# Will this change to a Trainium2 kernel pass its check?

The kernel runs 3 model parts in a row (gptneo, difft, gpt2xl) on the 8 cores of one Trainium2 chip. It is written with Tile and Bass and kept as a source tree under src/, which a build step joins into one file. The check builds it, runs it in the instruction-level simulator with the race detector on, and compares the outputs with a reference. The source before the change passes.

## The change

~~~diff
--- a/src/common/arena.py
+++ b/src/common/arena.py
@@ -22,18 +22,23 @@
         bisect.insort(placed, (at, at + size, born, dies))
         out[name] = at
     return out, max((p[1] for p in placed), default=0)
-def pack(rows, limit=0, tries=400):
-    rng = random.Random(1)
-    names = sorted(rows, key=lambda n: (-(rows[n][2] - rows[n][1] + 1) * rows[n][0], n))
-    best = place(rows, names)
-    for _ in range(tries):
-        if best[1] <= limit:
-            break
-        got = place(rows, names)
-        best = got if got[1] < best[1] else best
-        top = max(names, key=lambda n: got[0][n] + rows[n][0])
-        at = names.index(top)
-        names.insert(rng.randrange(at) if at else 0, names.pop(at))
+def pack(rows, limit=0, seeds=8, tries=1500):
+    best = None
+    for seed in range(1, seeds + 1):
+        rng = random.Random(seed)
+        names = sorted(rows, key=lambda n: ((rows[n][1] - rows[n][2]) * rng.uniform(0.7, 1.3), n))
+        now = place(rows, names)
+        for i in range(tries):
+            best = now if best is None or now[1] < best[1] else best
+            if best[1] <= limit:
+                return best
+            name = rng.choice([n for n in names if now[0][n] + rows[n][0] >= now[1] - BANK])
+            at = names.index(name)
+            trial = names[:at] + names[at + 1 :]
+            trial.insert(rng.randrange(at + 1), name)
+            then = place(rows, trial)
+            if then[1] <= now[1] + 3000 * (1 - i / tries) * rng.random():
+                names, now = trial, then
     return best
 def spans(order):
     first, last = {"start": -1, "end": len(order)}, {"start": -1, "end": len(order)}
--- a/src/common/ctx.py
+++ b/src/common/ctx.py
@@ -1,5 +1,4 @@
 from src.common.world import ACT, ALU
-LAST = {}
 class Ctx:
     def __init__(self, tc, ins, outs, arena):
         self.tc, self.nc, self.ins, self.outs, self.arena = tc, tc.nc, ins, outs, arena
@@ -22,5 +21,5 @@
         return nc.vector.tensor_scalar(out=out, in0=in_, scalar1=scale, scalar2=bias, op0=ALU.mult, op1=ALU.add)
 def chain(nc, out, pairs, first=True, last=True):
     for i, (lhsT, rhs) in enumerate(pairs):
-        LAST["pe"] = nc.tensor.matmul(out, lhsT=lhsT, rhs=rhs, start=first and i == 0, stop=last and i == len(pairs) - 1)
+        nc.tensor.matmul(out, lhsT=lhsT, rhs=rhs, start=first and i == 0, stop=last and i == len(pairs) - 1)
 
--- a/src/common/rows.py
+++ b/src/common/rows.py
@@ -17,5 +17,5 @@
     whole = nc.dram_tensor(f"{chunk.name}_whole", [chunk.tokens, width], BF16)
     rows_to_root(k, whole[:, :], rows, stream, chunk.blocks)
     yield
-    nc.sync.dma_start(out=out[chunk.span, :], in_=whole[:, :])
+    nc.sync.dma_start(out=out[chunk.span, :], in_=whole[:, :], max_dma_last_dim=2048)
 
--- a/src/common/stream.py
+++ b/src/common/stream.py
@@ -1,7 +1,6 @@
-from concourse import mybir
-from src.common.ctx import LAST
 RING = 16
-DESCRIPTOR = 1024
+DEPTH = 3
+ROW = 1024
 class Weight:
     def __init__(self, tiles, each):
         self.tiles, self.each = tiles, each
@@ -14,45 +13,53 @@
 class Ring:
     def __init__(self, tc, name, count=RING):
         self.tc, self.sems, self.turn = tc, [tc.alloc_semaphore(f"{name}{i}") for i in range(count)], 0
-    def send(self, tiles, transfers, cap=DESCRIPTOR, after=None):
+    def send(self, tiles, transfers, depth=DEPTH):
         sem = self.sems[self.turn % len(self.sems)]
         self.turn += 1
-        with self.tc.tile_critical(done={(sem, 16 * len(transfers)): tiles}) as section:
-            for engine, out, src in transfers:
-                engine.dma_start(out=out, in_=src, max_dma_last_dim=cap).then_inc(sem, 16)
-        if after is not None:
-            wait = mybir.DependencyInfo(mybir.DependencyClass.Sync, mybir.DependencyReason.DATA)
-            self.tc.add_manual_dep(section, after.ins.name, wait, reason="a load that starts no earlier, to leave the DMA engines to the exchanges")
+        with self.tc.tile_critical(done={(sem, 16 * len(transfers)): tiles}):
+            for i, (engine, out, src) in enumerate(transfers):
+                if i >= depth:
+                    engine.wait_ge(sem, 16 * (i - depth + 1))
+                engine.dma_start(out=out, in_=src).then_inc(sem, 16)
 class Stream:
     def __init__(self, k):
         self.k, self.lists, self.ring, self.weights = k, {}, Ring(k.tc, "load"), {}
-    def add(self, name, *sources, turned=False, cap=DESCRIPTOR):
-        self.lists[name] = sources, turned, cap
+    def add(self, name, *sources, turned=False):
+        self.lists[name] = sources, turned
     def issue(self, name):
         nc, a = self.k.nc, self.k.arena
         tiles, at, each = [], 0, None
-        sources, turned, cap = self.lists.pop(name)
+        sources, turned = self.lists.pop(name)
         while f"{name}.{len(tiles)}" in a.table:
             piece = f"{name}.{len(tiles)}"
             tile, (p, kt, _) = a.new(piece), a.table[piece][0]
             each = each or kt
             transfers, col = [], 0
             for src in sources:
-                cols = slice(col, col + src.shape[1])
-                col = cols.stop
+                wide = src.shape[1]
                 if turned:
-                    transfers.append((nc.sync, tile[:, :, cols], src.rearrange("(p k) c -> p k c", p=p)[:, at : at + kt, :]))
-                    continue
-                full = min(kt, src.shape[0] // p - at)
-                step = full if src.shape[1] * 2 <= DESCRIPTOR else 1
-                for i in range(0, full, step or 1):
-                    rows = src[(at + i) * p : (at + i + step) * p, :]
-                    transfers.append((nc.sync, tile[:, i : i + step, cols], rows.rearrange("(k p) c -> p k c", p=p)))
-                if full < kt:
-                    rest = src.shape[0] - (at + full) * p
-                    transfers.append((nc.sync, tile[:rest, full, cols], src[(at + full) * p :, :]))
-            self.ring.send([tile], transfers, cap, LAST.get("pe"))
+                    transfers.append((nc.sync, tile[:, :, col : col + wide], src.rearrange("(p k) c -> p k c", p=p)[:, at : at + kt, :]))
+                else:
+                    transfers += [(nc.sync, *t) for t in cut(tile, src, p, kt, at, col)]
+                col += wide
+            self.ring.send([tile], transfers, len(transfers) if turned else DEPTH)
             tiles.append(tile)
             at += kt
         self.weights[name] = Weight(tiles, each)
+def cut(tile, src, p, kt, at, col):
+    wide, left = src.shape[1], src.shape[0] - at * p
+    most = ROW // 2
+    step = max(1, most // wide)
+    full = min(kt, left // p)
+    for i in range(0, full, step):
+        n = min(step, full - i)
+        rows = src[(at + i) * p : (at + i + n) * p, :].rearrange("(k p) c -> p k c", p=p)
+        for c in range(0, wide, most):
+            end = min(c + most, wide)
+            yield tile[:, i : i + n, col + c : col + end], rows[:, :, c:end]
+    if full < kt:
+        rest = left - full * p
+        for c in range(0, wide, most):
+            end = min(c + most, wide)
+            yield tile[:rest, full, col + c : col + end], src[(at + full) * p :, c:end]
 
--- a/src/difft/config.py
+++ b/src/difft/config.py
@@ -4,6 +4,6 @@
 HIDDEN, MT = 512, 4
 EPS, SCALE, HEAD_GAIN, CUT = 1e-05, 0.102062073, 0.4, 0.6
 CHUNKS = {"A": Chunk("dA", 0, 1), "B": Chunk("dB", 1, 2), "C": Chunk("dC", 3, 1)}
-PIECES = {"A": 1, "B": 2, "C": 1}
+PIECES = {"A": 1, "B": 1, "C": 1}
 WIDEST = max(c.tokens for c in CHUNKS.values())
 
--- a/src/gpt2xl/cache.py
+++ b/src/gpt2xl/cache.py
@@ -1,18 +1,22 @@
-from src.common.ctx import LAST
 from src.common.world import BF16
 from src.gpt2xl.config import DH, HEADS, PAIRS, SEQS
 from src.gpt2xl.plan import P
 HALF = SEQS // 2
+HEADS_EACH = 8
+def slices(k, t, src, at):
+    for h in range(0, src.shape[1], HEADS_EACH):
+        end = min(h + HEADS_EACH, src.shape[1])
+        yield k.nc.sync, t[:, at + h : at + end, :], src[:, h:end, :]
 def load_keys(k, ring, half):
     src = k.ins[P + "k_past"][half * HALF : (half + 1) * HALF].rearrange("b h s e -> s (b h) e")
     t = k.arena.new("x_k")
-    ring.send([t], [(k.nc.sync, t[:], src)], after=LAST.get("pe"))
+    ring.send([t], list(slices(k, t, src, 0)))
 def load_values(k, ring):
     t, transfers = k.arena.new("x_v"), []
     for b in range(0, SEQS, HALF):
         src = k.ins[P + "v_past"][b : b + HALF].rearrange("b h s e -> s (b h) e")
-        transfers.append((k.nc.sync, t[:, b * HEADS : (b + HALF) * HEADS, :], src))
-    ring.send([t], transfers, after=LAST.get("pe"))
+        transfers += slices(k, t, src, b * HEADS)
+    ring.send([t], transfers)
 def heads_of(j, b):
     at = b * HEADS + 2 * j
     return slice(at, at + (2 if j < PAIRS - 1 else 1))
--- a/src/gptneo/config.py
+++ b/src/gptneo/config.py
@@ -7,5 +7,6 @@
 CHUNKS = {"A": A, "B": B}
 PARTS = {"A": A.part("gA", 0, 2), "B": B.part("gB", 2, 2), "C": B.part("gC", 4, 1)}
 PIECES = 2
+NORM_PIECES = 1
 WHOLE = {"A": "gA", "B": "gB", "C": "gB"}
 
--- a/src/gptneo/mlp.py
+++ b/src/gptneo/mlp.py
@@ -2,21 +2,18 @@
 from src.common.ctx import chain
 from src.common.spread import gathered
 from src.common.world import ACT, F32
-from src.gptneo.config import KT, MT, PARTS, PIECES, WHOLE
-AHEAD = 2
+from src.gptneo.config import KT, MT, NORM_PIECES, PARTS, PIECES, WHOLE
 def up(k, chunk):
     nc, a, n = k.nc, k.arena, chunk.name
     hid, w, b = a.new(f"{n}_hid"), k.w["g_wup"], k.vec["gptneo_b_up"]
-    x = gathered(k, n, KT, PIECES)
-    for m0 in range(0, MT, AHEAD):
-        ms = range(m0, m0 + AHEAD)
-        outs = [a.bank("mm", [128, 8, chunk.own], F32) for _ in ms]
+    x = gathered(k, n, KT, NORM_PIECES)
+    for m in range(MT):
+        out = a.bank("mm", [128, 8, chunk.own], F32)
         for lo, hi in ((0, KT // 2), (KT // 2, KT)):
-            for m, out in zip(ms, outs):
-                chain(nc, out, [(w(kt)[:, m * 128 : (m + 1) * 128], x(kt)) for kt in range(lo, hi)], lo == 0, hi == KT)
-                if hi == KT:
-                    nc.scalar.activation(out=hid[:, m, :, :], in_=out, func=ACT.Gelu_apprx_tanh, bias=b[:, m : m + 1], scale=1.0)
-                yield
+            chain(nc, out, [(w(kt)[:, m * 128 : (m + 1) * 128], x(kt)) for kt in range(lo, hi)], lo == 0, hi == KT)
+            if hi == KT:
+                nc.scalar.activation(out=hid[:, m, :, :], in_=out, func=ACT.Gelu_apprx_tanh, bias=b[:, m : m + 1], scale=1.0)
+            yield
 def down(k, part):
     a = k.arena
     chunk, own = PARTS[part]
--- a/src/gptneo/norm.py
+++ b/src/gptneo/norm.py
@@ -5,7 +5,7 @@
 def load(k, ring, blocks):
     for j in blocks:
         t = k.arena.new(f"g_x{j}")
-        ring.send([t], [(k.nc.sync, t[:], k.ins["gptneo_x"][j * 128 : (j + 1) * 128, :])], cap=4096)
+        ring.send([t], [(k.nc.sync, t[:], k.ins["gptneo_x"][j * 128 : (j + 1) * 128, :])])
 def load_gains(k, ring):
     t = k.arena.new("g_gb")
     ring.send([t], [(k.nc.sync, t[:, i, :], k.ins[f"gptneo_{n}"][:].rearrange("(p k) -> p k", p=128)) for i, n in enumerate(("g_a", "b_a"))])
--- a/src/gptneo/plan.py
+++ b/src/gptneo/plan.py
@@ -1,6 +1,6 @@
 from src.common import partial, spread, stream as st
 from src.common.world import BF16, F32, cut
-from src.gptneo.config import CHUNKS, DH, HEADS, HIDDEN, KT, MT, PARTS, PIECES, WIDTH
+from src.gptneo.config import CHUNKS, DH, HEADS, HIDDEN, KT, MT, NORM_PIECES, PARTS, PIECES, WIDTH
 P = "gptneo_"
 SPEC = {P + n: cut(2, 1) for n in ("w_q", "w_k", "w_v", "w_up")} | {P + n: cut(2, 0) for n in ("w_o", "w_down")} | {P + "b_up": cut(1, 0)}
 VECTORS = ("b_o", "g_m", "b_m", "b_down", "b_up")
@@ -36,7 +36,7 @@
         f"{n}_hid": ([128, MT, 8, c.own], BF16, f"{n}.up", "gA.down" if s == "A" else ("gB.down", "gC.down")),
     }
     TILES |= partial.rows(f"{n}1", c, KT, PIECES, f"{n}.wo", f"{n}.mid")
-    TILES |= spread.rows(n, c, KT, PIECES, f"{n}.mid", f"{n}.up")
+    TILES |= spread.rows(n, c, KT, NORM_PIECES, f"{n}.mid", f"{n}.up")
 for s, (c, _) in PARTS.items():
     n = c.name
     TILES |= {
@@ -46,7 +46,7 @@
     TILES |= partial.rows(f"{n}2", c, KT, PIECES, f"{n}.down", f"{n}.fin")
 def loads(stream, ins):
     for n in ("w_q", "w_k", "w_v"):
-        stream.add("g_" + n.replace("_", ""), ins[P + n], turned=True, cap=4096)
+        stream.add("g_" + n.replace("_", ""), ins[P + n], turned=True)
     for n in ("w_o", "w_up", "w_down"):
         stream.add("g_" + n.replace("_", ""), ins[P + n])
 
--- a/src/gptneo/proj.py
+++ b/src/gptneo/proj.py
@@ -2,7 +2,7 @@
 from src.common.colnorm import ColNorm
 from src.common.spread import Spread
 from src.common.world import ALU
-from src.gptneo.config import EPS, HEADS, KT, PIECES
+from src.gptneo.config import EPS, HEADS, KT, NORM_PIECES, PIECES
 def run(k, chunk):
     a, n = k.arena, chunk.name
     mixT = a.get(f"{n}_mixT")
@@ -13,6 +13,6 @@
     res, x1 = a.get(f"{n}_res"), a.new(f"{n}_x1")
     norm = ColNorm(k, x1[:], a.get("g_mean"), EPS, k.vec["gptneo_g_m"], k.vec["gptneo_b_m"])
     yield from total.add_parts(k, f"{n}1", KT, PIECES, res, x1, norm.add)
-    norm.finish(Spread(k, n, chunk, KT, PIECES))
+    norm.finish(Spread(k, n, chunk, KT, NORM_PIECES))
     nc.vector.tensor_tensor(out=res[:], in0=x1[:], in1=k.vec["gptneo_b_down"].unsqueeze(1).to_broadcast(list(res.shape)), op=ALU.add)
 
--- a/src/order.py
+++ b/src/order.py
@@ -6,32 +6,30 @@
 vec.turn gA.attn*2 gB.norm*5 gA.attn*1 gB.norm*5 gA.attn gB.norm
 g.own
 gA.wo
++g_wdown
 gB.qkv*2 gB.attn*1 gB.qkv*1 gA.mid*2 gB.attn*1 gB.qkv*1 gA.mid gB.qkv
-+g_wdown
 gB.attn*2 gA.up*2 gB.attn*1 gA.up*2 gB.attn*1 gA.up*2 gB.attn*1 gA.up*2 gB.attn
++d_wqkv +d_wo +x_k
 gB.wo d.const
-gA.up*4
-+d_wqkv +d_wo
-gA.up*2 gB.mid*1 gA.up gB.mid*1 gA.down*1 gB.mid gA.down*4
-+x_k
-gA.down
+gA.up*6 gB.mid*1 gA.up gB.mid*1 gA.down*1 gB.mid gA.down
 gB.up*4 gA.fin*2 gB.up*2 gA.fin*1 gB.up*2 x.cache*2 gB.up*2 x.cache*2 gB.up*2 dA.qkv*1 gB.up*2 dA.qkv gB.up
 +d_wgu
-dA.attn*1 gB.down*1 gA.fin*1 dA.attn*1 gB.down*1 gA.fin*1 dA.attn*1 gB.down*1 x.cache*2 dA.attn gB.down*1 dA.wo gB.down
+dA.attn*1 gB.down*1 x.cache*2 dA.attn*1 gB.down*1 gA.fin*1 x.cache*1 dA.attn*1 gB.down*1 gA.fin*1 dA.attn gB.down*1 dA.wo gB.down
 gA.fin
+gC.down*1
 +d_wdown
-gC.down*1 dA.mid*1 gC.down*1 dA.mid gC.down
-gB.fin*2 x.cache*2 gB.fin*1
+dA.mid*1 gC.down*1 dA.mid gC.down
+gB.fin*2 x.cache*2 gB.fin*1 x.cache*1
 dA.up*2 gC.fin*2 dA.up gC.fin*1 dA.down
++x_wqkv
 x.cache gB.fin*1
 dB.qkv*2 dA.fin*1 dB.attn*1 dB.qkv dA.fin*1 dB.attn*1 dC.qkv*1 dA.fin*1 gB.fin*1 dB.attn*1 dC.qkv
-+x_wqkv +x_wo x.bias
++x_wo x.bias +x_v
 gC.fin*1 dC.attn*1 dB.attn*1 gB.fin gC.fin*1 x.qkv*1 dC.attn*1 dB.attn dA.fin dC.attn*1
 dB.wo x.qkv dC.attn gC.fin
-+x_v
++x_wup
 dC.wo
-+x_wup
-x.attn*2 dB.mid*2 x.attn*2 dB.mid x.attn*1 dC.mid*1 x.attn*1
+x.attn*2 dB.mid*1 x.attn*1 dB.mid x.attn*2 dC.mid*1 x.attn*1
 +x_wdown
 dC.mid x.attn
 dB.up*2 x.wo dB.up
@@ -39,7 +37,7 @@
 dB.down
 dC.down
 x.up
-dB.fin*2
+dB.fin*1
 x.down
 dB.fin*2
 dC.fin*3
~~~

## Review

The change rewrites the arena packer, the weight-stream ring and the order list. Which files make up src/, and so where do the arena, the stream and the plans lie?

~~~text
$ wc -l src/*
    1 src/NAME
  206 src/build.py
   81 src/common/arena.py
    1 src/common/bass_.py
   57 src/common/colnorm.py
   22 src/common/consts.py
   25 src/common/ctx.py
   19 src/common/exchange.py
   23 src/common/order.py
   31 src/common/partial.py
    9 src/common/pipeline.py
   28 src/common/rownorm.py
   20 src/common/rows.py
   17 src/common/rsqrt.py
   10 src/common/softmax.py
   23 src/common/spread.py
   57 src/common/stream.py
   14 src/common/total.py
   27 src/common/vectors.py
   35 src/common/world.py
   48 src/difft/attention.py
    8 src/difft/config.py
   30 src/difft/enter.py
   12 src/difft/finish.py
   23 src/difft/mlp.py
   54 src/difft/plan.py
   17 src/difft/proj.py
   41 src/difft/qkv.py
   76 src/gpt2xl/attention.py
   40 src/gpt2xl/cache.py
    8 src/gpt2xl/config.py
   38 src/gpt2xl/enter.py
   60 src/gpt2xl/mlp.py
   15 src/gpt2xl/norm.py
   57 src/gpt2xl/plan.py
   33 src/gptneo/attention.py
   10 src/gptneo/config.py
   14 src/gptneo/finish.py
   24 src/gptneo/mlp.py
   49 src/gptneo/norm.py
   51 src/gptneo/plan.py
   17 src/gptneo/proj.py
   17 src/gptneo/qkv.py
    8 src/main.py
   49 src/order.py
   40 src/schedule.py
  108 src/stages.py
 1653 total
~~~

The listing puts the packer in src/common/arena.py, 81 lines, the ring in src/common/stream.py and the orders in src/order.py. How does arena.py give addresses, lifetimes and PSUM banks to the tiles, and what size limit does it enforce?

~~~text
$ cat -n src/common/arena.py | sed -n '1,80p'
1	import bisect
2	import math
3	import random
4	from concourse import mybir
5	from src.common.world import F32
6	ALIGN = 32
7	BANK = 2048
8	CAPACITY = 212_800
9	def size_of(shape, dtype, bufs):
10	    per = math.prod(shape[1:]) * mybir.dt.size(dtype)
11	    return (per + ALIGN - 1) // ALIGN * ALIGN * bufs
12	def place(rows, names):
13	    placed, out = [], {}
14	    for name in names:
15	        size, born, dies = rows[name]
16	        at = 0
17	        for off, end, b, d in placed:
18	            if b <= dies and born <= d:
19	                if off - at >= size:
20	                    break
21	                at = max(at, end)
22	        bisect.insort(placed, (at, at + size, born, dies))
23	        out[name] = at
24	    return out, max((p[1] for p in placed), default=0)
25	def pack(rows, limit=0, tries=400):
26	    rng = random.Random(1)
27	    names = sorted(rows, key=lambda n: (-(rows[n][2] - rows[n][1] + 1) * rows[n][0], n))
28	    best = place(rows, names)
29	    for _ in range(tries):
30	        if best[1] <= limit:
31	            break
32	        got = place(rows, names)
33	        best = got if got[1] < best[1] else best
34	        top = max(names, key=lambda n: got[0][n] + rows[n][0])
35	        at = names.index(top)
36	        names.insert(rng.randrange(at) if at else 0, names.pop(at))
37	    return best
38	def spans(order):
39	    first, last = {"start": -1, "end": len(order)}, {"start": -1, "end": len(order)}
40	    for i, (stage, _) in enumerate(order):
41	        first.setdefault(stage, i)
42	        last[stage] = i
43	    return first, last
44	def rows_of(order, tables):
45	    first, last = spans(order)
46	    table, rows = {}, {}
47	    for part in tables:
48	        for name, (shape, dtype, born, dies, *rest) in part.items():
49	            assert name not in table, name
50	            bufs = rest[0] if rest else 1
51	            table[name] = (shape, dtype, bufs)
52	            end = max(last[d] for d in (dies if isinstance(dies, tuple) else (dies,)))
53	            rows[name] = (size_of(shape, dtype, bufs), first[born], end)
54	            assert first[born] <= end, name
55	    return table, rows
56	class Arena:
57	    def __init__(self, tc, order, tables, banks):
58	        self.tc, self.banks, self.last = tc, banks, {}
59	        self.table, rows = rows_of(order, tables)
60	        self.offsets, self.high = pack(rows, CAPACITY)
61	        assert self.high <= CAPACITY, f"arena: {self.high} bytes of {CAPACITY}"
62	    def open(self, stack):
63	        self.sb = stack.enter_context(self.tc.tile_pool(name="arena", bufs=1))
64	        self.ps = stack.enter_context(self.tc.psum_pool(name="banks", bufs=1))
65	    def new(self, name):
66	        shape, dtype, bufs = self.table[name]
67	        tile = self.sb.tile(list(shape), dtype, name=name, tag=name, bufs=bufs, offset=self.offsets[name])
68	        self.last[name] = tile
69	        return tile
70	    def get(self, name):
71	        return self.last[name] if name in self.last else self.new(name)
72	    def bank(self, group, shape, dtype):
73	        first, count, each = self.banks[group]
74	        flat = self.ps.tile([128, each * BANK // 4], F32, name=f"ps_{group}", tag=group, bufs=count, offset=first * BANK)
75	        if dtype != F32:
76	            flat = flat[:].bitcast(dtype)
77	        flat = flat[: shape[0], : math.prod(shape[1:])]
78	        if len(shape) == 2:
79	            return flat
80	        names = "abcd"[: len(shape) - 1]
~~~

arena.py lines 44 to 61 take each tile's lifetime from first and last order positions and assert 212,800 bytes; the packer decides overlaps. Hazards named: SBUF reuse across issue points, semaphore turns in the ring, and sync-queue blocking by wait_ge. How does src/order.py place every stage and load before the change?

~~~text
$ cat -n src/order.py | sed -n '1,49p'
1	TEXT = """
2	+g_x01 +g_gb +g_wq +g_wk +g_wv +g_x234 +g_xown
3	gA.stat gA.norm
4	gA.qkv*2 gA.attn*1 gB.stat*1 gA.qkv*1 gA.attn*1 gA.qkv*1 gB.stat*1 gA.qkv*2 gB.stat
5	+g_wo +g_wup
6	vec.turn gA.attn*2 gB.norm*5 gA.attn*1 gB.norm*5 gA.attn gB.norm
7	g.own
8	gA.wo
9	gB.qkv*2 gB.attn*1 gB.qkv*1 gA.mid*2 gB.attn*1 gB.qkv*1 gA.mid gB.qkv
10	+g_wdown
11	gB.attn*2 gA.up*2 gB.attn*1 gA.up*2 gB.attn*1 gA.up*2 gB.attn*1 gA.up*2 gB.attn
12	gB.wo d.const
13	gA.up*4
14	+d_wqkv +d_wo
15	gA.up*2 gB.mid*1 gA.up gB.mid*1 gA.down*1 gB.mid gA.down*4
16	+x_k
17	gA.down
18	gB.up*4 gA.fin*2 gB.up*2 gA.fin*1 gB.up*2 x.cache*2 gB.up*2 x.cache*2 gB.up*2 dA.qkv*1 gB.up*2 dA.qkv gB.up
19	+d_wgu
20	dA.attn*1 gB.down*1 gA.fin*1 dA.attn*1 gB.down*1 gA.fin*1 dA.attn*1 gB.down*1 x.cache*2 dA.attn gB.down*1 dA.wo gB.down
21	gA.fin
22	+d_wdown
23	gC.down*1 dA.mid*1 gC.down*1 dA.mid gC.down
24	gB.fin*2 x.cache*2 gB.fin*1
25	dA.up*2 gC.fin*2 dA.up gC.fin*1 dA.down
26	x.cache gB.fin*1
27	dB.qkv*2 dA.fin*1 dB.attn*1 dB.qkv dA.fin*1 dB.attn*1 dC.qkv*1 dA.fin*1 gB.fin*1 dB.attn*1 dC.qkv
28	+x_wqkv +x_wo x.bias
29	gC.fin*1 dC.attn*1 dB.attn*1 gB.fin gC.fin*1 x.qkv*1 dC.attn*1 dB.attn dA.fin dC.attn*1
30	dB.wo x.qkv dC.attn gC.fin
31	+x_v
32	dC.wo
33	+x_wup
34	x.attn*2 dB.mid*2 x.attn*2 dB.mid x.attn*1 dC.mid*1 x.attn*1
35	+x_wdown
36	dC.mid x.attn
37	dB.up*2 x.wo dB.up
38	dC.up
39	dB.down
40	dC.down
41	x.up
42	dB.fin*2
43	x.down
44	dB.fin*2
45	dC.fin*3
46	dB.fin
47	x.fin
48	dC.fin
49	"""
~~~

Lines 12 to 61 of arena.py answer the arena question for addresses and lifetimes: lifetimes are order positions. Which generators sit behind the stage names, and what does src/stages.py show of the ring?

~~~text
$ cat -n src/stages.py | sed -n '1,80p'
1	from src.difft import attention as d_attention
2	from src.difft import enter as d_enter
3	from src.difft import finish as d_finish
4	from src.difft import mlp as d_mlp
5	from src.difft import proj as d_proj
6	from src.difft import qkv as d_qkv
7	from src.difft.config import CHUNKS as D_CHUNKS
8	from src.difft.config import KT as D_KT
9	from src.gpt2xl import attention as x_attention
10	from src.gpt2xl import cache as x_cache
11	from src.gpt2xl import enter as x_enter
12	from src.gpt2xl import mlp as x_mlp
13	from src.gptneo import attention as g_attention
14	from src.gptneo import finish as g_finish
15	from src.gptneo import mlp as g_mlp
16	from src.gptneo import norm as g_norm
17	from src.gptneo import proj as g_proj
18	from src.gptneo import qkv as g_qkv
19	from src.gptneo.config import CHUNKS as G_CHUNKS
20	from src.common.world import OWN
21	def handed(k, letter):
22	    return k.arena.get(f"g{letter}_y")[:, OWN if letter == "A" else 0 :, :D_KT]
23	def once(f):
24	    f()
25	    yield
26	def gptneo(k, letter, what):
27	    if what == "own":
28	        return g_norm.residual(k)
29	    if what == "down":
30	        return g_mlp.down(k, letter)
31	    if what == "fin":
32	        return g_finish.run(k, letter, lambda: d_enter.Entry(k, letter, handed(k, letter)))
33	    chunk = G_CHUNKS[letter]
34	    if what == "stat":
35	        return g_norm.standard(k, chunk)
36	    if what == "norm":
37	        return g_norm.run(k, chunk)
38	    if what == "qkv":
39	        return g_qkv.run(k, chunk)
40	    if what == "attn":
41	        return g_attention.run(k, chunk)
42	    if what == "wo":
43	        return g_proj.run(k, chunk)
44	    if what == "mid":
45	        return g_proj.mid(k, chunk)
46	    if what == "up":
47	        return g_mlp.up(k, chunk)
48	def difft(k, letter, what):
49	    chunk = D_CHUNKS[letter]
50	    if what == "qkv":
51	        return d_qkv.run(k, letter)
52	    if what == "attn":
53	        return d_attention.run(k, chunk)
54	    if what == "wo":
55	        return d_proj.run(k, letter)
56	    if what == "mid":
57	        return d_proj.mid(k, letter, handed(k, letter))
58	    if what == "up":
59	        return d_mlp.up(k, letter)
60	    if what == "down":
61	        return d_mlp.down(k, letter)
62	    if what == "fin":
63	        return d_finish.run(k, letter, (lambda rows: x_enter.tokens(k, rows)) if letter == "A" else None)
64	def gpt2xl(k, stream, what):
65	    if what == "bias":
66	        return once(lambda: (x_enter.constants(k), x_enter.biases(k)))
67	    if what == "cache":
68	        return x_cache.transpose_keys(k, stream.ring)
69	    if what == "qkv":
70	        return x_enter.run(k)
71	    if what == "attn":
72	        return x_attention.run(k)
73	    if what == "wo":
74	        return once(lambda: x_mlp.project(k))
75	    if what == "up":
76	        return x_mlp.up(k)
77	    if what == "down":
78	        return x_mlp.down(k)
79	    if what == "fin":
80	        return x_mlp.finish(k)
~~~

order.py places +x_k at line 16 after gA.down*4, and the change moves it before gB.wo; stages.py lines 66 to 68 give x.cache the stream ring. The new wait_ge counts to 16*(i-depth+1) with later transfers in flight. What do the docs say about semaphore waits that several transfers' increments can meet?

~~~text
$ grep -rnE 'semaphore race|race detector|wait_ge|in flight|out of order|any order|ambiguous|tile_critical' docs
(library or docs, not printed)
~~~

The ring question still needs the library side. Where in lib/concourse is the critical section with its done counts implemented, together with any check on waits inside the section?

~~~text
$ grep -rnE 'def tile_critical|done: |\bdone\b.*sem|sem_clear|semaphore race|SemaphoreRace|max_dma_last_dim' lib/concourse
(library or docs, not printed)
~~~

The grep in docs pointed to line 152 of docs/trainium-docs/engines/05-dma-engines.md, which says a partial count does not prove the earlier transfer landed when both are in flight on one semaphore, and to lines 118 to 157 of programming-models/02-tile.md. What does the Tile page say about waits inside a section with done counts?

~~~text
$ cat -n docs/trainium-docs/programming-models/02-tile.md | sed -n '116,185p'
(library or docs, not printed)
~~~

The library grep gave race_detector.pyi line 42 for the SemaphoreRace class and tile_rust.pyi line 849 for the section, but not the rule. What exactly does the DMA page around line 152 say of a wait with several transfers on one semaphore, and does the detector report it?

~~~text
$ cat -n docs/trainium-docs/engines/05-dma-engines.md | sed -n '140,172p'
(library or docs, not printed)
~~~

02-tile.md says that, in a section with done=, Tile offsets the body's own wait_ge on a listed semaphore by what that semaphore had counted at entry; line 152 of the DMA page says that, of two transfers in flight on one semaphore, the later can fill the count awaited for the earlier, without naming the detector. How does race_detector.pyi, lines 1 to 80, define SemaphoreRace?

~~~text
$ cat -n lib/concourse/race_detector.pyi | sed -n '1,80p'
(library or docs, not printed)
~~~

The class line alone does not show when a wait on a partial count is reported. Which lines of the library describe a semaphore wait met by different increments, or unordered increments on one queue?

~~~text
$ grep -rnE 'SemaphoreRace|semaphore.race|increments? (that|which|can|could|may|is|are) .*(wait|order)|wait.*(different|other|unordered) increment' lib/concourse
(library or docs, not printed)
~~~

race_detector.pyi gives no rule for SemaphoreRace, so the throttle wait in Ring.send stays open; the arena fit of the earlier x_k and d_wqkv loads is open too. Where in docs is it written whether several transfers of one queue on one semaphore, with a wait for a partial count, are reported?

~~~text
$ grep -rnE 'SemaphoreRace|[Rr]ace detector.*(semaphore|increment|queue)|(semaphore|increment|queue).*[Rr]ace detector|(one|same|share[sd]?) (a |one )?semaphore.*(simulat|detect|report)|simulator.*(FIFO|in order|same queue)' docs
(library or docs, not printed)
~~~

Whichever rule the docs give, the other users of the ring's semaphores and of the piece counts matter as well. Which lines of src wait on, increment or send through a semaphore, and which lines use PIECES, so that both sides of each count can be compared?

~~~text
$ grep -rnE 'wait_ge|then_inc|wait_inc|\.send\(|Ring\(|PIECES|alloc_semaphore|tile_critical|"x_k"|"x_v"|manual_schedule' src
src/stages.py:90:    if tile == "x_k":
src/stages.py:92:    if tile == "x_v":
src/gptneo/proj.py:5:from src.gptneo.config import EPS, HEADS, KT, PIECES
src/gptneo/proj.py:10:    yield from partial.run(k, chunk, k.w["g_wo"], acts, KT, f"{n}1", PIECES, "av")
src/gptneo/proj.py:15:    yield from total.add_parts(k, f"{n}1", KT, PIECES, res, x1, norm.add)
src/gptneo/proj.py:16:    norm.finish(Spread(k, n, chunk, KT, PIECES))
src/gptneo/norm.py:8:        ring.send([t], [(k.nc.sync, t[:], k.ins["gptneo_x"][j * 128 : (j + 1) * 128, :])], cap=4096)
src/gptneo/norm.py:11:    ring.send([t], [(k.nc.sync, t[:, i, :], k.ins[f"gptneo_{n}"][:].rearrange("(p k) -> p k", p=128)) for i, n in enumerate(("g_a", "b_a"))])
src/gptneo/config.py:9:PIECES = 2
src/gptneo/mlp.py:5:from src.gptneo.config import KT, MT, PARTS, PIECES, WHOLE
src/gptneo/mlp.py:10:    x = gathered(k, n, KT, PIECES)
src/gptneo/mlp.py:24:    yield from partial.run(k, chunk, k.w["g_wdown"], [hid[:, m, :, own] for m in range(MT)], KT, f"{chunk.name}2", PIECES)
src/gptneo/plan.py:3:from src.gptneo.config import CHUNKS, DH, HEADS, HIDDEN, KT, MT, PARTS, PIECES, WIDTH
src/gptneo/plan.py:38:    TILES |= partial.rows(f"{n}1", c, KT, PIECES, f"{n}.wo", f"{n}.mid")
src/gptneo/plan.py:39:    TILES |= spread.rows(n, c, KT, PIECES, f"{n}.mid", f"{n}.up")
src/gptneo/plan.py:46:    TILES |= partial.rows(f"{n}2", c, KT, PIECES, f"{n}.down", f"{n}.fin")
src/gptneo/finish.py:2:from src.gptneo.config import KT, PARTS, PIECES, WHOLE
src/gptneo/finish.py:9:    yield from total.add_parts(k, f"{n}2", KT, PIECES, a.get(f"{WHOLE[part]}_res")[:, own, :], y, entry.add)
src/schedule.py:37:        stack.enter_context(tc.manual_schedule(engines=ORDERED))
src/common/colnorm.py:57:            spread.send(piece, h)
src/common/stream.py:16:        self.tc, self.sems, self.turn = tc, [tc.alloc_semaphore(f"{name}{i}") for i in range(count)], 0
src/common/stream.py:20:        with self.tc.tile_critical(done={(sem, 16 * len(transfers)): tiles}) as section:
src/common/stream.py:22:                engine.dma_start(out=out, in_=src, max_dma_last_dim=cap).then_inc(sem, 16)
src/common/stream.py:28:        self.k, self.lists, self.ring, self.weights = k, {}, Ring(k.tc, "load"), {}
src/common/stream.py:54:            self.ring.send([tile], transfers, cap, LAST.get("pe"))
src/common/exchange.py:7:        cc.wait_inc(recv, inc, acquire=[sync])
src/difft/proj.py:4:from src.difft.config import CHUNKS, EPS, KT, PAIR, PIECES
src/difft/proj.py:10:    yield from partial.run(k, chunk, k.w["d_wo"], acts, KT, f"{n}1", PIECES[letter], "av")
src/difft/proj.py:16:    yield from total.add_parts(k, f"{n}1", KT, PIECES[letter], y, x1, norm.add)
src/difft/proj.py:17:    norm.finish(Spread(k, f"{n}2", chunk, KT, PIECES[letter]))
src/difft/config.py:7:PIECES = {"A": 1, "B": 2, "C": 1}
src/difft/mlp.py:5:from src.difft.config import CHUNKS, HIDDEN, KT, MT, PIECES
src/difft/mlp.py:8:    hid, w, x = a.new(f"{chunk.name}_hid"), k.w["d_wgu"], gathered(k, f"{chunk.name}2", KT, PIECES[letter])
src/difft/mlp.py:23:    yield from partial.run(k, chunk, k.w["d_wdown"], [hid[:, m, :] for m in range(MT)], KT, f"{n}2", PIECES[letter])
src/difft/plan.py:3:from src.difft.config import CHUNKS, DQ, DV, HIDDEN, KT, MT, PAIR, PIECES, WIDEST, WIDTH
src/difft/plan.py:45:    TILES |= spread.rows(f"{n}1", c, KT, PIECES[s], f"g{s}.fin", f"{n}.qkv")
src/difft/plan.py:46:    TILES |= partial.rows(f"{n}1", c, KT, PIECES[s], f"{n}.wo", f"{n}.mid")
src/difft/plan.py:47:    TILES |= spread.rows(f"{n}2", c, KT, PIECES[s], f"{n}.mid", f"{n}.up")
src/difft/plan.py:48:    TILES |= partial.rows(f"{n}2", c, KT, PIECES[s], f"{n}.down", f"{n}.fin")
src/difft/enter.py:5:from src.difft.config import CHUNKS, CUT, EPS, HEAD_GAIN, KT, PIECES, WIDTH
(53 lines in all)
~~~

The docs grep printed no line that says the detector reports a partial count, and the src grep printed 40 of 53 matches, none of the printed ones a wait_ge in the old source. Open hazards are the detector's rule, the arena fit, x_k reuse, queue order and the piece counts. Does the check accept the throttled ring?

## Verdict

1. The change rewrites the packer, drops the dependency on LAST, splits loads in cut and slices, throttles Ring.send with wait_ge, sets difft's B piece count and the new NORM_PIECES to 1 and moves loads.
2. Semaphores: old stream.py lines 20 to 22 start the transfers with no wait_ge in the body; readers wait for the total, 16 * len(transfers). Now the fourth transfer waits for 16 * (3 - 3 + 1) = 16 while three transfers, 48 increments, may be in flight on that semaphore. 05-dma-engines.md line 152 says that a later transfer's early completions can fill such a count. No wait orders the three, so different increments can meet the wait. 02-tile.md line 157 adds the entry count, which does not separate them. The detector's own rule was not found, so a report is likely, not shown.
3. Readers still wait for the full total by the done key, so stale data from the throttle is unlikely.
4. SBUF: arena.py lines 44 to 61 recompute lifetimes from the new order and assert 212,800 bytes. Whether the packer fits the earlier x_k and d_wqkv was not computed; open.
5. Pieces: the change swaps NORM_PIECES in at plan.py line 39, proj.py line 16 and mlp.py line 10 together; spread.py was not read, so this is open but likely consistent.
6. Queue order: the throttle waits on transfers issued before it, so a cycle is unlikely; src/schedule.py line 37 was not followed, and x_k's reuse in cache.py stays open.
7. The wait in step 2 weighs most: semaphore race.

Forecast: semaphore race.

## The check

~~~text
tile_stack_gptneo_difft_gpt2xl.py: 45 modules, 1504 lines
E   concourse.bass_interp.WorkerRaceCondition: Worker process crashed during simulation: 1 (exit code 1), 2 (exit code 1), 3 (exit code 1), 4 (exit code 1), 5 (exit code 1), 6 (exit code 1), 7 (exit code 1), 8 (exit code 1)
E   Worker 1 raised bass_rust.SemaphoreRace: SP (I-543) waits for semaphore $113 load12 >= 16, which can be met by SP (I-539) (incremented it to 16) and also by SP (I-541) (incremented it to 48): on hardware the wait may pass after either.
E   (The other workers' errors are in this exception's `raised`, and on stderr.)
1 failed
~~~

## Finding the cause

The check names load12 >= 16 on SP, met by I-539 and by I-541, so the partial count fires as traced. Which lines of the changed stream.py choose the semaphore and the count, and what depth do its callers pass?

~~~text
$ cat -n src/common/stream.py | sed -n '1,65p'
1	RING = 16
2	DEPTH = 3
3	ROW = 1024
4	class Weight:
5	    def __init__(self, tiles, each):
6	        self.tiles, self.each = tiles, each
7	    def __call__(self, kt):
8	        return self.tiles[kt // self.each][:, kt % self.each, :]
9	def rows(name, shape, dtype, dies, pieces=1):
10	    p, kt, c = shape
11	    each = -(-kt // pieces)
12	    return {f"{name}.{i}": ([p, min(each, kt - i * each), c], dtype, f"+{name}", dies) for i in range(pieces)}
13	class Ring:
14	    def __init__(self, tc, name, count=RING):
15	        self.tc, self.sems, self.turn = tc, [tc.alloc_semaphore(f"{name}{i}") for i in range(count)], 0
16	    def send(self, tiles, transfers, depth=DEPTH):
17	        sem = self.sems[self.turn % len(self.sems)]
18	        self.turn += 1
19	        with self.tc.tile_critical(done={(sem, 16 * len(transfers)): tiles}):
20	            for i, (engine, out, src) in enumerate(transfers):
21	                if i >= depth:
22	                    engine.wait_ge(sem, 16 * (i - depth + 1))
23	                engine.dma_start(out=out, in_=src).then_inc(sem, 16)
24	class Stream:
25	    def __init__(self, k):
26	        self.k, self.lists, self.ring, self.weights = k, {}, Ring(k.tc, "load"), {}
27	    def add(self, name, *sources, turned=False):
28	        self.lists[name] = sources, turned
29	    def issue(self, name):
30	        nc, a = self.k.nc, self.k.arena
31	        tiles, at, each = [], 0, None
32	        sources, turned = self.lists.pop(name)
33	        while f"{name}.{len(tiles)}" in a.table:
34	            piece = f"{name}.{len(tiles)}"
35	            tile, (p, kt, _) = a.new(piece), a.table[piece][0]
36	            each = each or kt
37	            transfers, col = [], 0
38	            for src in sources:
39	                wide = src.shape[1]
40	                if turned:
41	                    transfers.append((nc.sync, tile[:, :, col : col + wide], src.rearrange("(p k) c -> p k c", p=p)[:, at : at + kt, :]))
42	                else:
43	                    transfers += [(nc.sync, *t) for t in cut(tile, src, p, kt, at, col)]
44	                col += wide
45	            self.ring.send([tile], transfers, len(transfers) if turned else DEPTH)
46	            tiles.append(tile)
47	            at += kt
48	        self.weights[name] = Weight(tiles, each)
49	def cut(tile, src, p, kt, at, col):
50	    wide, left = src.shape[1], src.shape[0] - at * p
51	    most = ROW // 2
52	    step = max(1, most // wide)
53	    full = min(kt, left // p)
54	    for i in range(0, full, step):
55	        n = min(step, full - i)
56	        rows = src[(at + i) * p : (at + i + n) * p, :].rearrange("(k p) c -> p k c", p=p)
57	        for c in range(0, wide, most):
58	            end = min(c + most, wide)
59	            yield tile[:, i : i + n, col + c : col + end], rows[:, :, c:end]
60	    if full < kt:
61	        rest = left - full * p
62	        for c in range(0, wide, most):
63	            end = min(c + most, wide)
64	            yield tile[:rest, full, col + c : col + end], src[(at + full) * p :, c:end]
~~~

The message alone does not show which callers share a ring. Which lines of src create a Ring, call ring.send, or wait on a semaphore, so that all users of the load semaphores are known?

~~~text
$ grep -rnE 'wait_ge|then_inc|ring\.send\(|Ring\(|alloc_semaphore|sems' src
src/gptneo/norm.py:8:        ring.send([t], [(k.nc.sync, t[:], k.ins["gptneo_x"][j * 128 : (j + 1) * 128, :])])
src/gptneo/norm.py:11:    ring.send([t], [(k.nc.sync, t[:, i, :], k.ins[f"gptneo_{n}"][:].rearrange("(p k) -> p k", p=128)) for i, n in enumerate(("g_a", "b_a"))])
src/common/stream.py:15:        self.tc, self.sems, self.turn = tc, [tc.alloc_semaphore(f"{name}{i}") for i in range(count)], 0
src/common/stream.py:17:        sem = self.sems[self.turn % len(self.sems)]
src/common/stream.py:22:                    engine.wait_ge(sem, 16 * (i - depth + 1))
src/common/stream.py:23:                engine.dma_start(out=out, in_=src).then_inc(sem, 16)
src/common/stream.py:26:        self.k, self.lists, self.ring, self.weights = k, {}, Ring(k.tc, "load"), {}
src/common/stream.py:45:            self.ring.send([tile], transfers, len(transfers) if turned else DEPTH)
src/common/exchange.py:4:    with k.tc.collective(replica_groups=GROUPS, shared_outs=[sync], sems=1, stream=stream) as cc:
src/common/exchange.py:5:        (recv,) = cc.sems
src/gpt2xl/cache.py:13:    ring.send([t], list(slices(k, t, src, 0)))
src/gpt2xl/cache.py:19:    ring.send([t], transfers)
~~~

The library's stub for the section is at tile_rust.pyi line 849 by the earlier grep. What does it say about several keys for one tile and about waits on listed semaphores in the body?

~~~text
$ cat -n lib/concourse/tile_rust.pyi | sed -n '845,900p'
(library or docs, not printed)
~~~

The printed output shows worker 1's report alone. Which semaphores, counts and instructions do the reports of the other workers in check.log name, and does any name something other than a load semaphore?

~~~text
$ grep -rnE 'waits for semaphore|RaceCondition:|SemaphoreRace:|warning|Warning' check.log
29:bass_rust.SemaphoreRace: SP (I-543) waits for semaphore $113 load12 >= 16, which can be met by SP (I-539) (incremented it to 16) and also by SP (I-541) (incremented it to 48): on hardware the wait may pass after either.
43:bass_rust.SemaphoreRace: SP (I-543) waits for semaphore $113 load12 >= 16, which can be met by SP (I-539) (incremented it to 16) and also by SP (I-541) (incremented it to 48): on hardware the wait may pass after either.
57:bass_rust.SemaphoreRace: SP (I-543) waits for semaphore $113 load12 >= 16, which can be met by SP (I-539) (incremented it to 16) and also by SP (I-541) (incremented it to 48): on hardware the wait may pass after either.
71:bass_rust.SemaphoreRace: SP (I-543) waits for semaphore $113 load12 >= 16, which can be met by SP (I-539) (incremented it to 16) and also by SP (I-541) (incremented it to 48): on hardware the wait may pass after either.
85:bass_rust.SemaphoreRace: SP (I-543) waits for semaphore $113 load12 >= 16, which can be met by SP (I-539) (incremented it to 16) and also by SP (I-541) (incremented it to 48): on hardware the wait may pass after either.
99:bass_rust.SemaphoreRace: SP (I-543) waits for semaphore $113 load12 >= 16, which can be met by SP (I-539) (incremented it to 16) and also by SP (I-541) (incremented it to 48): on hardware the wait may pass after either.
113:bass_rust.SemaphoreRace: SP (I-543) waits for semaphore $113 load12 >= 16, which can be met by SP (I-539) (incremented it to 16) and also by SP (I-541) (incremented it to 48): on hardware the wait may pass after either.
127:bass_rust.SemaphoreRace: SP (I-543) waits for semaphore $113 load12 >= 16, which can be met by SP (I-539) (incremented it to 16) and also by SP (I-541) (incremented it to 48): on hardware the wait may pass after either.
141:E   concourse.bass_interp.WorkerRaceCondition: Worker process crashed during simulation: 1 (exit code 1), 2 (exit code 1), 3 (exit code 1), 4 (exit code 1), 5 (exit code 1), 6 (exit code 1), 7 (exit code 1), 8 (exit code 1)
142:E   Worker 1 raised bass_rust.SemaphoreRace: SP (I-543) waits for semaphore $113 load12 >= 16, which can be met by SP (I-539) (incremented it to 16) and also by SP (I-541) (incremented it to 48): on hardware the wait may pass after either.
~~~

The tile_rust.pyi lines show that done takes a dict of several keys but state no rule; by 02-tile.md, a tile listed with more than one key counts as done once every one of those values has come. check.log names the same pair in every printed report. Does one semaphore per transfer in flight end the report?

The message names SP I-543, which waits for load12 >= 16. That is line 22 of src/common/stream.py, which the change added: engine.wait_ge(sem, 16 * (i - depth + 1)). With depth 3 and i = 3 the count is 16 * (3 - 3 + 1) = 16. The transfers before it increment the same semaphore at line 23 with nothing between them: I-539 brings it to 16 and I-541 brings it to 48. A later transfer's completions can fill the first 16, so the wait proves no particular transfer. The old ring had no wait in the body, and readers waited for the section's full total. A throttle with one semaphore per transfer in flight would avoid this, if each transfer's count is waited for before the next transfer on that semaphore starts.

~~~diff
--- a/src/common/stream.py
+++ b/src/common/stream.py
@@ -14,12 +14,14 @@
     def __init__(self, tc, name, count=RING):
         self.tc, self.sems, self.turn = tc, [tc.alloc_semaphore(f"{name}{i}") for i in range(count)], 0
     def send(self, tiles, transfers, depth=DEPTH):
-        sem = self.sems[self.turn % len(self.sems)]
-        self.turn += 1
-        with self.tc.tile_critical(done={(sem, 16 * len(transfers)): tiles}):
+        lanes = min(depth, len(transfers))
+        sems = [self.sems[(self.turn + j) % len(self.sems)] for j in range(lanes)]
+        self.turn += lanes
+        with self.tc.tile_critical(done={(sem, 16 * len(transfers[j::lanes])): tiles for j, sem in enumerate(sems)}):
             for i, (engine, out, src) in enumerate(transfers):
-                if i >= depth:
-                    engine.wait_ge(sem, 16 * (i - depth + 1))
+                sem = sems[i % lanes]
+                if i >= lanes:
+                    engine.wait_ge(sem, 16 * (i // lanes))
                 engine.dma_start(out=out, in_=src).then_inc(sem, 16)
 class Stream:
     def __init__(self, k):
~~~

The SemaphoreRace on the load semaphores likely goes, since each wait has one transfer that can meet it, and readers wait for every lane's full count. The kernel likely passes; the remaining doubt is a later fault in the changed order that the first error hid.

~~~text
tile_stack_gptneo_difft_gpt2xl.py: 45 modules, 1506 lines
Relative error of output 0 in the simulator: 4.206e-03
Relative error of output 1 in the simulator: 5.975e-03
Relative error of output 2 in the simulator: 7.247e-03
1 passed
~~~

The fix was run again with one part left out at a time (lines of the changed kernel):
- src/common/stream.py:17: needed; without it: E   NameError: name 'sems' is not defined
- src/common/stream.py:21: needed; without it: E   NameError: name 'sem' is not defined

## Why

In the changed src/common/stream.py, Ring.send put a section's transfers on one semaphore and, at line 22, made SP wait on it once depth of them had been started; with depth 3 the first wait was for 16. The check raised SemaphoreRace: I-543's wait for load12 >= 16 can be met by I-539 (to 16) and also by I-541 (to 48). With the rest of the change kept, spreading the transfers over min(depth, len(transfers)) semaphores, each wait counting its own lane, made the check pass; the left-out runs end in NameError and isolate nothing further.

Here a wait for part of a section's count failed with several transfers in flight on that semaphore, while sections without a wait_ge, as before the change, and waits on one lane's full count so far, as in the patch, held.

Read before the verdict: src/common/arena.py:1-80, src/order.py:1-49, src/stages.py:1-80, docs/trainium-docs/programming-models/02-tile.md:116-185, docs/trainium-docs/engines/05-dma-engines.md:140-172, lib/concourse/race_detector.pyi:1-80.
